# Will this change to a Trainium2 kernel pass its check?

The kernel runs 3 model parts in a row (bertl, olmo1, exaone) on the 8 cores of one Trainium2 chip. It is written with Tile and Bass and kept as a source tree under src/, which a build step joins into one file. The check builds it, runs it in the instruction-level simulator with the race detector on, and compares the outputs with a reference. The source before the change passes.

## The change

~~~diff
--- a/src/olmo1/plan.py
+++ b/src/olmo1/plan.py
@@ -34,7 +34,7 @@
         *ring(bf, "o_act", 3, (3 * P,), "ab", "gb3"),
     ]
     for s in range(SLICES):
-        out += [bf(f"o_w{n}.{s}", (KD, KF * P // SLICES), ("a1", "qa", "qb", "ab")[s], f"gb{s}") for n in "gu"]
+        out += [bf(f"o_w{n}.{s}", (KD, KF * P // SLICES), ("a1", "qb", "qb", "ab")[s], f"gb{s}") for n in "gu"]
     for g, (q, n, f, d) in enumerate((("d1", "qb", "ga", "da"), ("qa", "ab", "gb0", "db"))):
         out += [
             *norms.plan(f"o_n1.{g}", ROWS, 2, q, q),
--- a/src/schedule.py
+++ b/src/schedule.py
@@ -26,7 +26,7 @@
 from src.olmo1 import norm as o_norm
 from src.olmo1 import plan as o_plan
 STAGES = ["start", "q0", "q1", "a1", "u0", "d0", "u1", "d1", "qa", "qb", "ab", "ga", "da", "gb0", "gb1", "gb2", "gb3", "db", "tail"]
-RINGS = {"mm": [0, 1, 2], "up": [0, 1, 2, 5], "ln": [3, 4], "pv": [5], "sc": [3, 4], "tp": [6, 7], "l3": [5, 6, 7]}
+RINGS = {"mm": [0, 1, 2], "up": [0, 1, 2, 5], "ln": [5], "pv": [5], "sc": [3, 4], "tp": [6, 7], "l3": [5, 6, 7]}
 IN_ORDER = {ENG.PE, ENG.Activation, ENG.DVE, ENG.Pool, ENG.SP}
 def plan():
     return inbox.plan("start", "tail") + consts.plan("start", "tail") + b_plan.buffers() + o_plan.buffers() + e_plan.buffers()
@@ -72,7 +72,7 @@
     norm0, project1, norm1 = b_oproj.finish(cx, 0), b_oproj.project(cx, 1), b_oproj.finish(cx, 1)
     lead(norm0, 1)
     cx.enter("u0")
-    drain(norm0, project1)
+    drain(project1, norm0)
     lead(norm1, 1)
     drain(o_load.turn_tables(cx))
     fold = o_load.fold_qkv_weights(cx)
@@ -97,19 +97,20 @@
         lead(stage, 1)
     cx.enter("qa")
     qkv0 = o_entry.qkv(cx, 0)
+    f1, n1 = b_finish.run(cx, 1), o_entry.norm(cx, 1)
+    lead(f1, 2)
     lead(qkv0, 1)
     o_load.o_weights(cx)
-    o_load.gate_weights(cx, 1)
+    lead(qkv0, 6)
+    lead(n1, 1)
     drain(qkv0)
-    f1, n1 = b_finish.run(cx, 1), o_entry.norm(cx, 1)
-    lead(f1, 2)
-    lead(n1, 1)
     cx.enter("qb")
     a0 = o_attention.run(cx, (0,))
     lead(a0, 1)
     drain(n1, a0)
     qkv1, norm0 = o_entry.qkv(cx, 1), o_norm.run(cx, 0)
     lead(qkv1, 4)
+    o_load.gate_weights(cx, 1)
     o_load.gate_weights(cx, 2)
     lead(qkv1, 2)
     lead(norm0, 2)
~~~

## Review

The diff moves f1, n1 and gate_weights(cx, 1) in the stages qa and qb, swaps drain(norm0, project1) and shrinks ring ln to bank 5. This read takes src/schedule.py from line 26 to line 105 to see how stages, lead and drain are used. What order of generator steps do the hunks leave?

~~~text
$ cat -n src/schedule.py | sed -n '26,105p'
26	from src.olmo1 import norm as o_norm
27	from src.olmo1 import plan as o_plan
28	STAGES = ["start", "q0", "q1", "a1", "u0", "d0", "u1", "d1", "qa", "qb", "ab", "ga", "da", "gb0", "gb1", "gb2", "gb3", "db", "tail"]
29	RINGS = {"mm": [0, 1, 2], "up": [0, 1, 2, 5], "ln": [3, 4], "pv": [5], "sc": [3, 4], "tp": [6, 7], "l3": [5, 6, 7]}
30	IN_ORDER = {ENG.PE, ENG.Activation, ENG.DVE, ENG.Pool, ENG.SP}
31	def plan():
32	    return inbox.plan("start", "tail") + consts.plan("start", "tail") + b_plan.buffers() + o_plan.buffers() + e_plan.buffers()
33	def run(tc, ins, outs):
34	    with ExitStack() as stack:
35	        cx = Ctx(tc, ins, outs, stack, plan(), STAGES, RINGS)
36	        cx.y0 = [tc.nc.dram_tensor(f"y0_{s}", [CORES, 48, 1024], BF16) for s in range(2)]
37	        cx.y1 = tc.nc.dram_tensor("y1_0", [CORES, 16, 2048], BF16)
38	        drams = [d[:, :, :] for d in [*cx.y0, cx.y1]]
39	        stack.enter_context(exchange.opened(cx, inbox.SIZES, drams, 80))
40	        stack.enter_context(tc.manual_schedule(engines=IN_ORDER))
41	        first_layer(cx)
42	        second_layer(cx)
43	        both_last(cx)
44	def first_layer(cx):
45	    scalar, vector = cx.nc.scalar.copy, cx.nc.vector.tensor_copy
46	    act.want(cx, act.EXP)
47	    warm(cx, 7)
48	    consts.build(cx)
49	    b_load.first(cx)
50	    b_load.o_weights(cx)
51	    o_load.qkv_weights(cx)
52	    b_load.ffn_weights(cx)
53	    o_load.tables(cx)
54	    o_load.vectors(cx)
55	    cx.core = cx.nc.gpsimd.partition_id()
56	    b_load.residuals(cx, 0)
57	    b_load.residuals(cx, 1)
58	    consts.build_mine(cx)
59	    o_load.constants(cx)
60	    cx.enter("q0")
61	    qkv0 = b_qkv.run(cx, 0)
62	    lead(qkv0, 3)
63	    b_load.vectors(cx, "qvec", vector)
64	    drain(qkv0)
65	    cx.enter("q1")
66	    weave(b_attention.run(cx, 0), b_qkv.run(cx, 1))
67	    cx.enter("a1")
68	    drain(b_attention.run(cx, 1))
69	    o_load.gate_weights(cx, 0)
70	    b_load.vectors(cx, "fvec", scalar)
71	    drain(b_oproj.project(cx, 0))
72	    norm0, project1, norm1 = b_oproj.finish(cx, 0), b_oproj.project(cx, 1), b_oproj.finish(cx, 1)
73	    lead(norm0, 1)
74	    cx.enter("u0")
75	    drain(norm0, project1)
76	    lead(norm1, 1)
77	    drain(o_load.turn_tables(cx))
78	    fold = o_load.fold_qkv_weights(cx)
79	    scalar(cx.new("o_vec")[:], cx.t["o_vec16"][:])
80	    lead(fold, 2)
81	    up0 = b_ffn.up(cx, 0)
82	    lead(up0, 2)
83	    drain(norm1)
84	    drain(up0)
85	    cx.enter("d0")
86	    weave(b_ffn.down(cx, 0, ("dve", "act")), some(fold, 3))
87	    cx.enter("u1")
88	    up1 = b_ffn.up(cx, 1)
89	    weave(some(up1, 3), fold)
90	    drain(b_oproj.residual(cx, 0), b_oproj.residual(cx, 1), up1)
91	    act.want(cx, act.EXP)
92	def second_layer(cx):
93	    f0, n0 = b_finish.run(cx, 0), o_entry.norm(cx, 0)
94	    cx.enter("d1")
95	    d1 = b_ffn.down(cx, 1, ("act", "act"))
96	    for stage in (f0, d1, f0, n0, d1, n0, d1):
97	        lead(stage, 1)
98	    cx.enter("qa")
99	    qkv0 = o_entry.qkv(cx, 0)
100	    lead(qkv0, 1)
101	    o_load.o_weights(cx)
102	    o_load.gate_weights(cx, 1)
103	    drain(qkv0)
104	    f1, n1 = b_finish.run(cx, 1), o_entry.norm(cx, 1)
105	    lead(f1, 2)
~~~

Line 75 drains norm0 before project1 today, and lines 100 to 105 run qkv0 before f1 and n1; the change puts project1 before the rest of norm0, f1 before qkv0, and n1's first step between lead(qkv0, 6) and drain(qkv0). The diff also changes the o_wg.1 and o_wu.1 start stage in src/olmo1/plan.py. Which buffers does that plan declare, and from which stage to which do they live?

~~~text
$ cat -n src/olmo1/plan.py | sed -n '1,62p'
1	from src.common import norms
2	from src.common.arena import bf, f32, ring
3	from src.common.dims import CORES, OWN, P
4	from src.olmo1.config import D, GROUPS, HALF, HEADS, KD, KF, KHALF, QKV, SLICES, T, TILES, own
5	VEC = {"lo": 0, "hi": KHALF, "g_m": 2 * KHALF}
6	NVEC = 2 * KHALF + KD
7	ROWS = 3 * OWN
8	def buffers():
9	    out = [
10	        bf("o_wlo", (KHALF, QKV), "start", "u1"),
11	        bf("o_whi", (KHALF, QKV), "start", "u1"),
12	        bf("o_wqkv", (KHALF, QKV), "u0", "qb"),
13	        *ring(bf, "o_fold", 4, (QKV,), "u0", "u1"),
14	        bf("o_wo", (HEADS, D), "qa", "ab"),
15	        *ring(bf, "o_wdown", 2, (KF // 2, D), "ab", "db"),
16	        bf("o_vec16", (NVEC,), "start", "u0"),
17	        f32("o_vec", (NVEC,), "q0", "gb0"),
18	        *[bf(f"o_{n}16", (TILES, P), "start", "u0") for n in ("cos", "sin")],
19	        *[bf(f"o_{n}", (T,), "u0", "qb") for n in ("cos", "sin")],
20	        bf("o_swap", (P,), "start", "qb"),
21	        bf("o_mask", (P,), "start", "ab"),
22	        *ring(bf, "o_raw", 3, (3 * P,), "qa", "qb"),
23	        *[x for n in ("o_turn", "o_scaled") for x in ring(bf, n, 2, (3 * P,), "qa", "qb")],
24	        bf("o_qT", (HEADS, T), "qa", "ab"),
25	        bf("o_kT", (HEADS, T), "qa", "ab"),
26	        bf("o_v", (TILES, HEADS * P), "qa", "ab"),
27	        *[x for n in ("o_raw_p", "o_p") for x in ring(bf, n, 3, (T,), "qb", "ab")],
28	        *ring(f32, "o_col", 4, (3,), "qb", "ab"),
29	        *ring(bf, "o_pT", 3, (TILES, P), "qb", "ab"),
30	        *ring(bf, "o_mix", 2, (HEADS, P), "qb", "ab"),
31	        *ring(bf, "o_part", 8, (512,), "qb", "ab"),
32	        *ring(bf, "o_sum", 8, (512,), "da", "db"),
33	        bf("o_rows", (3, D), "gb3", "tail", OWN),
34	        *ring(bf, "o_act", 3, (3 * P,), "ab", "gb3"),
35	    ]
36	    for s in range(SLICES):
37	        out += [bf(f"o_w{n}.{s}", (KD, KF * P // SLICES), ("a1", "qa", "qb", "ab")[s], f"gb{s}") for n in "gu"]
38	    for g, (q, n, f, d) in enumerate((("d1", "qb", "ga", "da"), ("qa", "ab", "gb0", "db"))):
39	        out += [
40	            *norms.plan(f"o_n1.{g}", ROWS, 2, q, q),
41	            bf(f"o_n.{g}", (HALF,), q, q, ROWS),
42	            bf(f"o_nT.{g}", (KHALF, own(g)), q, q),
43	            *norms.plan(f"o_n2.{g}", own(g), 4, n, f),
44	            bf(f"o_m.{g}", (D,), n, f, own(g)),
45	            bf(f"o_x16.{g}", (D,), n, "gb3" if g else "da", own(g)),
46	            bf(f"o_hT.{g}", (KD, own(g)), n, f),
47	            bf(f"o_hid.{g}", (KF, len(GROUPS[g]) * P), f if g else "ab", d),
48	        ]
49	    return out
50	def normed_in(cx, g, half):
51	    n = CORES * KHALF * own(g) // 2
52	    tile = cx.t[("in_n", "in_s0")[g]]
53	    return tile[:, half * n : (half + 1) * n].rearrange("p (r k t) -> p r k t", r=CORES, k=KHALF // 2)
54	def hidden_tiles(cx, g):
55	    return [cx.t[n] for n in (("in_n",), ("in_s0", "in_s1"))[g]]
56	def hidden_in(cx, g, k):
57	    tiles = hidden_tiles(cx, g)
58	    per = KD // len(tiles)
59	    view = tiles[k // per].rearrange("p (r k t) -> p r k t", r=CORES, k=per)
60	    return view[:, :, k % per, :]
61	def y1_in(cx, j):
62	    return cx.t[("in_s0", "in_s1", "in_n")[j - 1]][:, :D]
~~~

Lines 37, 40 to 42 of src/olmo1/plan.py give o_wg.1 and o_wu.1 the start qa, and o_n1.1, o_n.1 and o_nT.1 a life in qa alone. Besides those tiles, the ring ln from the diff moves from banks 3 and 4 to bank 5. Which code draws banks from which ring over the whole of src?

~~~text
$ grep -rnE '"(ln|pv|up|sc|l3|tp|mm)"|RINGS|rings|def (psum|bank|enter|new|lead|drain|weave|some)|\.bank\(|tile_wait|tile_pool' src
src/olmo1/norm.py:15:        banks = side_by_side(cx, ("tp", "mm")[g], rows, per)
src/olmo1/finish.py:14:        bank = cx.bank("mm", [OWN, 512])
src/olmo1/attention.py:10:        live[i, h] = scores = cx.bank("sc", [P, (i + 1) * P])
src/olmo1/attention.py:28:            live[i] = cx.bank("pv", [P, HEADS, P])
src/olmo1/attention.py:44:        cx.pipe.copy("project", ("dve", "act")[n % 2], cx.bank("mm", [P, 512]), pairs, part[:], [mix, cx.t["o_wo"]], part)
src/olmo1/ffn.py:22:            cx.pipe.run(f"gate_{n}", engine, cx.bank("mm", [P, width]), pairs, evacuate, [w, *hidden_tiles(cx, g)], results)
src/olmo1/ffn.py:37:        cx.pipe.copy("down", ("dve", "act")[n % 2], cx.bank("mm", [P, 512]), pairs, part[:], used, part)
src/olmo1/load.py:23:        bank = cx.bank("tp", [P, TILES, P], dtype=src.dtype)
src/olmo1/entry.py:33:        banks = [cx.bank("up", [P, width]) for _ in "qkv"]
src/olmo1/entry.py:60:    swapped = cx.bank("sc", [P, width])
src/bertl/finish.py:9:    norm, banks = Layer(cx, f"b_n2.{s}"), side_by_side(cx, "ln", MINE, 2)
src/bertl/attention.py:10:    mix, out = cx.new(f"b_mix.{s}"), cx.bank("pv", [P, N])
src/bertl/attention.py:14:        live[h, i] = scores = cx.bank("sc", [P, N])
src/bertl/ffn.py:9:    banks = [cx.bank("up", [P, N]) for _ in range(KF)]
src/bertl/ffn.py:29:    cx.pipe.run("up", "act", bank, pairs, evacuate, [t["b_wup"], inbox], [hid, t["b_fvec"]], first=False)
src/bertl/ffn.py:38:            cx.pipe.copy("down", engines[n], cx.bank("mm", [P, HALF]), pairs, part[:], used, part)
src/bertl/qkv.py:14:        bank = cx.bank("mm", [P, N])
src/bertl/qkv.py:18:    bank = cx.bank("mm", [P, TILES, P])
src/bertl/oproj.py:8:    cx.live["b_ln", s] = norm, banks = Layer(cx, f"b_n1.{s}"), side_by_side(cx, "mm", MINE, 2)
src/schedule.py:29:RINGS = {"mm": [0, 1, 2], "up": [0, 1, 2, 5], "ln": [3, 4], "pv": [5], "sc": [3, 4], "tp": [6, 7], "l3": [5, 6, 7]}
src/schedule.py:35:        cx = Ctx(tc, ins, outs, stack, plan(), STAGES, RINGS)
src/schedule.py:164:    e_load.gate_weights(cx, "up")
src/common/arena.py:44:    def __init__(self, tc, stack, bufs, stages, rings):
src/common/arena.py:51:        self.rings, self.turn, self.count = rings, dict.fromkeys(rings, 0), 0
src/common/arena.py:53:    def enter(self, stage):
src/common/arena.py:60:    def new(self, name):
src/common/arena.py:68:    def bank(self, role, shape, dtype=F32):
src/common/arena.py:69:        ring = self.rings[role]
src/common/order.py:1:def drain(*stages):
src/common/order.py:5:def weave(*stages):
src/common/order.py:9:def lead(stage, pieces):
src/common/order.py:12:def some(stage, pieces):
src/common/matmul.py:11:        bank = cx.bank(role, [P, 512])
src/common/matmul.py:21:    bank = cx.bank("mm", [P, 512])
src/common/matmul.py:29:        bank = cx.bank("tp", [P, per, tokens], dtype=BF16)
src/common/context.py:12:    def __init__(self, tc, ins, outs, stack, bufs, stages, rings):
src/common/context.py:16:        self.arena = Arena(tc, stack, bufs, stages, rings)
src/common/context.py:19:    def new(self, name):
src/common/context.py:22:    def bank(self, role, shape, **kw):
src/common/context.py:23:        return self.arena.bank(role, shape, **kw)
(56 lines in all)
~~~

The listing shows that ring ln is drawn in src/bertl/finish.py line 9 through side_by_side, that up is drawn in src/olmo1/entry.py line 33, and that src/common/arena.py line 68 hands banks out. How does the arena place a tile, end its life at a stage, and pick a bank when its previous tile is still in use?

~~~text
$ cat -n src/common/arena.py | sed -n '1,80p'
1	from dataclasses import dataclass
2	from src.common.dims import BF16, F32, P
3	SBUF_BYTES = 212480
4	BANK_BYTES = 2048
5	ALIGN = 64
6	POWERS = (0.25, 0.5, 0.75, 1, 1.25, 1.5, 2, 3)
7	@dataclass
8	class Buf:
9	    name: str
10	    free: tuple
11	    dtype: object
12	    first: str
13	    last: str
14	    parts: int = P
15	    offset: int = -1
16	    @property
17	    def nbytes(self):
18	        n = 4 if self.dtype == F32 else 2
19	        for d in self.free:
20	            n *= d
21	        return -(-n // ALIGN) * ALIGN
22	def pack(bufs, stages):
23	    at = {s: i for i, s in enumerate(stages)}
24	    life = lambda b: at[b.last] - at[b.first] + 1
25	    tries = [fit(sorted(bufs, key=lambda b: -(b.nbytes**p) * life(b) ** q), at) for p in POWERS for q in (0, *POWERS)]
26	    top, offsets = min(tries, key=lambda x: x[0])
27	    for b in bufs:
28	        b.offset = offsets[b.name]
29	    return top
30	def fit(order, at):
31	    placed, offsets = [], {}
32	    for b in order:
33	        lo, hi = at[b.first], at[b.last]
34	        assert lo <= hi, b.name
35	        pos = 0
36	        for start, end in sorted((s, e) for s, e, first, last in placed if first <= hi and lo <= last):
37	            if pos + b.nbytes <= start:
38	                break
39	            pos = max(pos, end)
40	        offsets[b.name] = pos
41	        placed.append((pos, pos + b.nbytes, lo, hi))
42	    return max(end for _, end, _, _ in placed), offsets
43	class Arena:
44	    def __init__(self, tc, stack, bufs, stages, rings):
45	        self.plan = {b.name: b for b in bufs}
46	        assert len(self.plan) == len(bufs), "two buffers of one name"
47	        used = pack(bufs, stages)
48	        assert used <= SBUF_BYTES, f"the plan needs {used} bytes a partition"
49	        self.sbuf = stack.enter_context(tc.sbuf_pool(name="arena", bufs=1))
50	        self.psum = stack.enter_context(tc.psum_pool(name="banks", bufs=1))
51	        self.rings, self.turn, self.count = rings, dict.fromkeys(rings, 0), 0
52	        self.stages, self.stage = stages, 0
53	    def enter(self, stage):
54	        assert self.stages.index(stage) >= self.stage, stage
55	        self.stage = self.stages.index(stage)
56	    def alive(self, name):
57	        b = self.plan[name]
58	        assert self.stages.index(b.first) <= self.stage <= self.stages.index(b.last), (name, self.stages[self.stage])
59	        return b
60	    def new(self, name):
61	        b = self.alive(name)
62	        return self.sbuf.tile([b.parts, *b.free], b.dtype, offset=b.offset, name=name)
63	    def slot(self, name):
64	        turn = self.turn.setdefault(name, 0)
65	        self.turn[name] += 1
66	        count = sum(n.rpartition(".")[0] == name for n in self.plan)
67	        return self.new(f"{name}.{turn % count}")
68	    def bank(self, role, shape, dtype=F32):
69	        ring = self.rings[role]
70	        at = ring[self.turn[role] % len(ring)]
71	        self.turn[role] += 1
72	        self.count += 1
73	        size = 4 if dtype == F32 else 2
74	        for d in shape[1:]:
75	            size *= d
76	        assert size <= BANK_BYTES, shape
77	        return self.psum.tile(shape, dtype, offset=at * BANK_BYTES, name=f"{role}{self.count}")
78	def ring(make, name, slots, *rest):
79	    return [make(f"{name}.{i}", *rest) for i in range(slots)]
80	def bf(name, free, first, last, parts=P):
~~~

The earlier listing for the rings shows that src/bertl/finish.py line 9 draws the banks of ring ln through side_by_side, and that src/common/matmul.py line 11 calls cx.bank for a role. How many banks does one such call draw, and which tiles share a bank?

~~~text
$ cat -n src/common/matmul.py | sed -n '1,50p'
1	from src.common.dims import BF16, P
2	def accumulate(cx, out, pairs, first=True, last=True):
3	    end = len(pairs) - 1
4	    for i, (lhsT, rhs) in enumerate(pairs):
5	        cx.last_pe = ins = cx.nc.tensor.matmul(out, lhsT, rhs, start=first and i == 0, stop=last and i == end)
6	    return ins
7	def side_by_side(cx, role, rows, chunks):
8	    stride = 32 if rows <= 32 else 64
9	    outs = []
10	    while len(outs) < chunks:
11	        bank = cx.bank(role, [P, 512])
12	        outs += [bank[at : at + rows, :] for at in range(0, P, stride)]
13	    return outs[:chunks]
14	def accumulate_chunks(cx, outs, steps):
15	    for i, (lhsT, rhs) in enumerate(steps):
16	        for n, out in enumerate(outs):
17	            cx.last_pe = cx.nc.tensor.matmul(out, lhsT, rhs(n), start=i == 0, stop=i == len(steps) - 1)
18	def warm(cx, n):
19	    zero = cx.new("warm")
20	    cx.nc.vector.memset(zero[:], 0.0)
21	    bank = cx.bank("mm", [P, 512])
22	    for i in range(n):
23	        cx.nc.tensor.matmul(bank[:], zero[:, :P], zero[:], start=i == 0, stop=i == n - 1)
24	def flip(cx, src, blocks, tokens, evacuate, group=8):
25	    per = min(blocks, 1024 // tokens, group)
26	    view = src.rearrange("t (p k) -> t k p", k=blocks)
27	    for k0 in range(0, blocks, per):
28	        n = min(per, blocks - k0)
29	        bank = cx.bank("tp", [P, per, tokens], dtype=BF16)
30	        for i in range(n):
31	            cx.nc.tensor.transpose(bank[:, i, :], view[:, k0 + i, :], cx.t["ident"][:tokens, :tokens])
32	        evacuate(bank[:, :n, :], k0, n)
~~~

Line 8 and lines 10 to 13 of src/common/matmul.py answer the draw: one bank gives slices at 32 or 64 partitions, so two chunks need one bank, and line 29 of src/schedule.py now puts both ln turns on bank 5, shared with up and pv. In src/bertl/finish.py, when does the generator draw, write and last read that bank?

~~~text
$ cat -n src/bertl/finish.py | sed -n '1,40p'
1	from src.bertl.config import EPS, HALF, MINE, TILES
2	from src.bertl.plan import part_in
3	from src.common.consts import fold_window
4	from src.common.dims import CORES, OWN
5	from src.common.matmul import accumulate_chunks, side_by_side
6	from src.common.norms import Layer
7	def run(cx, s):
8	    t = cx.t
9	    norm, banks = Layer(cx, f"b_n2.{s}"), side_by_side(cx, "ln", MINE, 2)
10	    halves = [slice(n * HALF, (n + 1) * HALF) for n in range(2)]
11	    steps = [(t["resid"][:], lambda n: t[f"b_x1.{s}"][:, halves[n]])]
12	    steps += [(fold_window(cx, j, MINE), lambda n, j=j: part_in(cx, s, j)[:, halves[n]]) for j in range(TILES)]
13	    accumulate_chunks(cx, banks, steps)
14	    for bank in banks:
15	        norm.feed(bank)
16	    yield
17	    norm.close(EPS)
18	    z, y0 = cx.new(f"b_z.{s}"), cx.new(f"b_y0.{s}")
19	    for at, bank in zip(halves, banks):
20	        norm.centre(z[:, at], bank, t["b_gm"][:, at])
21	    for at in halves:
22	        norm.scale(y0[:, at], z[:, at], t["b_bm"][:, at])
23	    yield
24	def output(cx, s):
25	    cx.ex.gather(cx.y0[s][:, :, :], cx.t[f"b_y0.{s}"][:], "R p n -> S R p n")
26	def store(cx, s):
27	    out = cx.outs[0].rearrange("(s j r i) n -> s j r i n", s=2, r=CORES, i=OWN)
28	    for j in range(TILES):
29	        cx.nc.sync.dma_start(out=out[s, j], in_=cx.y0[s][:, OWN * j : OWN * (j + 1), :])
~~~

The listing for the rings names src/olmo1/entry.py line 33 as a drawer of up and line 60 as a drawer of sc, and the diff puts f1 before qkv0 from that file and n1's first step between lead(qkv0, 6) and drain(qkv0). Which steps of norm and qkv draw, write and read banks and the tiles o_n1.1, o_n.1 and o_nT.1, and where do the yields stand?

~~~text
$ cat -n src/olmo1/entry.py | sed -n '1,80p'
1	from src.common.dims import ALU, CORES, OWN, P
2	from src.common.matmul import accumulate, flip
3	from src.common.norms import Layer
4	from src.common.softmax import turn
5	from src.olmo1.config import E, EPS, GROUPS, HEADS, KHALF, SCALE, own, span
6	from src.olmo1.plan import ROWS, normed_in
7	def norm(cx, g):
8	    nc, x = cx.nc, cx.t[f"b_y0.{g}"]
9	    norm = Layer(cx, f"o_n1.{g}")
10	    for i in range(2):
11	        norm.feed(x[:, i * 512 : (i + 1) * 512])
12	    norm.close(EPS)
13	    n, nT = cx.new(f"o_n.{g}"), cx.new(f"o_nT.{g}")
14	    norm.norm(n[:], x[:])
15	    yield
16	    def out(bank, k0, c):
17	        nc.vector.tensor_copy(nT[:, k0 : k0 + c, :], bank[:, :, ROWS - own(g) :])
18	        cx.ex.gather(normed_in(cx, g, k0 // c), nT[:, k0 : k0 + c, :], "R p k t -> S p R k t")
19	    flip(cx, n, KHALF, ROWS, out, group=KHALF // 2)
20	    yield
21	def by_sender(ap):
22	    return ap.rearrange("p (j r i) -> p r j i", r=CORES, i=OWN)
23	def gathered(ap):
24	    return ap.rearrange("p (r j i) -> p r j i", r=CORES, i=OWN)
25	def qkv(cx, g):
26	    nc, t, at = cx.nc, cx.t, span(g)
27	    if g == 0:
28	        for n in ("o_qT", "o_kT", "o_v"):
29	            cx.new(n)
30	    width = at.stop - at.start
31	    late = []
32	    for h in range(HEADS):
33	        banks = [cx.bank("up", [P, width]) for _ in "qkv"]
34	        for half in range(2):
35	            every = normed_in(cx, g, half)
36	            for part, (n, scale) in enumerate((("o_qT", SCALE), ("o_kT", 1.0), ("o_v", 1.0))):
37	                cols = slice((part * HEADS + h) * E, (part * HEADS + h + 1) * E)
38	                pairs = [(t["o_wqkv"][:, half * KHALF // 2 + k, cols], every[:, :, k, :]) for k in range(KHALF // 2)]
39	                accumulate(cx, banks[part][:], pairs, first=half == 0, last=half == 1)
40	                if half:
41	                    raw = cx.arena.slot("o_raw")[:, :width]
42	                    nc.scalar.mul(by_sender(raw), gathered(banks[part]), scale)
43	                    late.append((n, raw, h))
44	                yield
45	                if len(late) > 1:
46	                    place(cx, g, *late.pop(0))
47	    place(cx, g, *late.pop(0))
48	    yield
49	def place(cx, g, n, raw, h):
50	    t, at = cx.t, span(g)
51	    if n == "o_v":
52	        tiles = slice(GROUPS[g][0], GROUPS[g][-1] + 1)
53	        turn(cx, raw, t[n][:, tiles, h * E : (h + 1) * E], len(GROUPS[g]), cx.nc.scalar.copy)
54	    else:
55	        rotate(cx, raw, t[n][:, h, at], at)
56	def rotate(cx, raw, dst, at):
57	    v, t = cx.nc.vector, cx.t
58	    width = at.stop - at.start
59	    turned, scaled = (cx.arena.slot(n)[:, :width] for n in ("o_turn", "o_scaled"))
60	    swapped = cx.bank("sc", [P, width])
61	    cx.nc.tensor.matmul(swapped[:], t["o_swap"][:], raw, start=True, stop=True)
62	    v.tensor_tensor(scaled, raw, t["o_cos"][:, at], ALU.mult)
63	    v.tensor_tensor(turned, swapped[:], t["o_sin"][:, at], ALU.mult)
64	    v.tensor_tensor(dst, scaled, turned, ALU.add)
~~~

Lines 9 to 22 of src/bertl/finish.py show the ln bank drawn and last read within two steps, so f1 is done with bank 5 before line 33 of src/olmo1/entry.py draws up; lines 17 to 19 there put the read of o_n.1 in n1's second step. Swapping norm0 and project1 remains. Which mm banks do norm0 and project1 use, and when are they read, per src/bertl/oproj.py?

~~~text
$ cat -n src/bertl/oproj.py | sed -n '1,60p'
1	from src.bertl.config import EPS, HALF, KD, MINE, PARTS
2	from src.bertl.plan import VEC, mix_in, x1_in
3	from src.common.dims import ACT, ALU, CORES
4	from src.common.matmul import accumulate_chunks, flip, side_by_side
5	from src.common.norms import Layer
6	def project(cx, s):
7	    t, mix = cx.t, mix_in(cx, s)
8	    cx.live["b_ln", s] = norm, banks = Layer(cx, f"b_n1.{s}"), side_by_side(cx, "mm", MINE, 2)
9	    at = lambda n: slice(n * HALF, (n + 1) * HALF)
10	    steps = [(t["resid"][:], lambda n: t[f"b_xown.{s}"][:, at(n)])]
11	    steps += [(mix[:, r, :], lambda n, r=r: t["b_wo"][:, r, at(n)]) for r in range(CORES)]
12	    accumulate_chunks(cx, banks, steps)
13	    for bank in banks:
14	        norm.feed(bank)
15	    yield
16	def finish(cx, s):
17	    nc, t = cx.nc, cx.t
18	    norm, banks = cx.live.pop(("b_ln", s))
19	    norm.close(EPS)
20	    norm.shift()
21	    normed, x1T = cx.new(f"b_n.{s}"), cx.new(f"b_x1T.{s}")
22	    norm.norm(normed[:, :HALF], banks[0])
23	    norm.norm_act(normed[:, HALF:], banks[1])
24	    yield
25	    def out(bank, k0, n):
26	        for k in range(k0, k0 + n):
27	            gain, bias = (t["b_fvec"][:, VEC[c] + k : VEC[c] + k + 1] for c in ("g_a", "b_a"))
28	            if k % 2:
29	                nc.vector.tensor_scalar(x1T[:, k, :], bank[:, k - k0, :], gain, bias, ALU.mult, ALU.add)
30	            else:
31	                nc.scalar.activation(x1T[:, k, :], bank[:, k - k0, :], ACT.Identity, bias=bias, scale=gain)
32	        cx.ex.gather(x1_in(cx, s, k0 // n), x1T[:, k0 : k0 + n, :], "R p k t -> S p R k t")
33	    flip(cx, normed, KD, MINE, out, group=KD // PARTS)
34	    yield
35	def residual(cx, s):
36	    v, t, x1 = cx.nc.vector, cx.t, cx.t[f"b_x1.{s}"][:MINE, :]
37	    v.tensor_tensor(x1, t[f"b_n.{s}"][:], t["b_ga"][:], ALU.mult)
38	    v.tensor_tensor(x1, x1, t["b_ba"][:], ALU.add)
39	    yield
~~~

Line 8 of src/bertl/oproj.py shows project1 drawing one mm bank of three; norm0's bank is last read at lines 22 and 23, before line 24 yields, so the swap overwrites no live bank. n1 still reads o_n.1 in qb, after the diff's lead(a0, 1). Which tiles does a0's first step, src/olmo1/attention.py, allocate there under the changed packing?

~~~text
$ cat -n src/olmo1/attention.py | sed -n '1,48p'
1	from src.common import softmax
2	from src.common.dims import P
3	from src.common.matmul import accumulate
4	from src.common.order import pipeline
5	from src.olmo1.config import E, HEADS
6	from src.olmo1.plan import part_in
7	def run(cx, tiles):
8	    nc, t, live = cx.nc, cx.t, {}
9	    def score(i, h):
10	        live[i, h] = scores = cx.bank("sc", [P, (i + 1) * P])
11	        at = slice(i * P, (i + 1) * P)
12	        nc.tensor.matmul(scores[:], t["o_qT"][:, h, at], t["o_kT"][:, h, : at.stop], start=True, stop=False)
13	        nc.tensor.matmul(scores[:, at], t["ident"][:], t["o_mask"][:], start=False, stop=True)
14	    def exp(i, h):
15	        raw, col = cx.arena.slot("o_raw_p"), cx.arena.slot("o_col")
16	        softmax.exp(cx, live[i, h][:], raw[:, : (i + 1) * P], col)
17	        live[i, h] = raw, col
18	    def divide(i, h):
19	        prob, (raw, col) = cx.arena.slot("o_p"), live[i, h]
20	        softmax.divide(cx, prob[:, : (i + 1) * P], raw[:, : (i + 1) * P], col)
21	        live[i, h] = prob
22	    def turn(i, h):
23	        probT = cx.arena.slot("o_pT")
24	        softmax.turn(cx, live[i, h], probT[:, : i + 1, :], i + 1, (nc.vector.tensor_copy, nc.scalar.copy)[h])
25	        live[i, h] = probT
26	    def mixing(i, h):
27	        if h == 0:
28	            live[i] = cx.bank("pv", [P, HEADS, P])
29	        accumulate(cx, live[i][:, h, :], [(t["o_v"][:, k, h * E : (h + 1) * E], live[i, h][:, k, :]) for k in range(i + 1)])
30	        if h == HEADS - 1:
31	            mix = cx.arena.slot("o_mix")
32	            nc.vector.tensor_copy(mix[:], live[i][:])
33	            live[i] = mix
34	    def output(i, h):
35	        if h == HEADS - 1:
36	            project(cx, i, live[i])
37	    units = [(i, h) for i in tiles for h in range(HEADS)]
38	    yield from pipeline(units, (0, score), (0, exp), (1, divide), (2, turn), (3, mixing), (4, output))
39	def project(cx, j, mix):
40	    for n in range(4):
41	        part = cx.arena.slot("o_part")
42	        at = slice(n * 512, (n + 1) * 512)
43	        pairs = [(mix[:, h, :], cx.t["o_wo"][:, h, at]) for h in range(HEADS)]
44	        cx.pipe.copy("project", ("dve", "act")[n % 2], cx.bank("mm", [P, 512]), pairs, part[:], [mix, cx.t["o_wo"]], part)
45	        cx.ex.scatter(part_in(cx, j)[:, at], part[:], "R (S i) n -> S (R i) n")
~~~

Lines 10, 15 and 38 of src/olmo1/attention.py show a0 drawing an sc bank, o_raw_p and o_col in its opening step; whether the repack lays these on o_n.1 is open. Line 29 of src/bertl/ffn.py, printed in the bank listing, hands up banks to cx.pipe.run. Is up1's use of bank 5 over when f0 draws bank 5, and how many steps has down?

~~~text
$ cat -n src/bertl/ffn.py | sed -n '1,45p'
1	from src.bertl.config import HALF, KD, KF, N, PARTS, TILES
2	from src.bertl.plan import VEC, part_in, x1_in
3	from src.common.act import GELU, activation, want
4	from src.common.dims import ACT, CORES, OWN, P
5	from src.common.matmul import accumulate
6	def up(cx, s):
7	    t, hid = cx.t, cx.new(f"b_hid.{s}")
8	    w = t["b_wup"].rearrange("p k (m f) -> p k f m", f=KF)
9	    banks = [cx.bank("up", [P, N]) for _ in range(KF)]
10	    per = KD // PARTS
11	    for part in range(PARTS):
12	        x1 = x1_in(cx, s, part)
13	        for f, bank in enumerate(banks):
14	            pairs = [(w[:, part * per + k, f, :], x1[:, :, k, :]) for k in range(per)]
15	            if part < PARTS - 1:
16	                accumulate(cx, bank[:], pairs, first=part == 0, last=False)
17	            else:
18	                gelu(cx, bank, pairs, t[f"in_s{s}"], hid, f)
19	                yield
20	        if part < PARTS - 1:
21	            yield
22	def gelu(cx, bank, pairs, inbox, hid, f):
23	    t = cx.t
24	    bias = t["b_fvec"][:, VEC["b_up"] + f : VEC["b_up"] + f + 1]
25	    by_owner = hid[:, f, :].rearrange("p (j r i) -> p r j i", r=CORES, i=OWN)
26	    turned = lambda b: b.rearrange("p (r j i) -> p r j i", r=CORES, i=OWN)
27	    want(cx, GELU)
28	    evacuate = lambda b: activation(cx, by_owner, turned(b), ACT.Gelu_apprx_tanh, bias=bias)
29	    cx.pipe.run("up", "act", bank, pairs, evacuate, [t["b_wup"], inbox], [hid, t["b_fvec"]], first=False)
30	def down(cx, s, engines):
31	    t = cx.t
32	    for j in range(TILES):
33	        for n in range(2):
34	            part = cx.arena.slot("b_part")
35	            at = slice(n * HALF, (n + 1) * HALF)
36	            pairs = [(t[f"b_hid.{s}"][:, f, j * P : (j + 1) * P], t["b_wdown"][:, f, at]) for f in range(KF)]
37	            used = [t[f"b_hid.{s}"], t["b_wdown"]]
38	            cx.pipe.copy("down", engines[n], cx.bank("mm", [P, HALF]), pairs, part[:], used, part)
39	            cx.ex.scatter(part_in(cx, s, j)[:, at], part[:], "R (S i) n -> S (R i) n")
40	        yield
~~~

Lines 7 to 29 of src/bertl/ffn.py do not end the question: the four up banks go through cx.pipe.run, whose waits are not shown; down yields once per tile at line 40. The moved f1, n1, project1 and gate_weights also rest on exchange and queue order. Where does src/common define pipe, gather and scatter, and which semaphore waits do they issue?

~~~text
$ grep -rnE 'class |def (run|copy|gather|scatter|opened|take|flush|feed|close|centre|scale|norm|send|_[a-z]+)|wait_ge|then_inc|semaphore|critical|wait_for|add_dep|remote|dma_start|next\(|for .* in stage' src/common
src/common/arena.py:8:class Buf:
src/common/arena.py:43:class Arena:
src/common/home.py:4:def send(cx, slot, in_, landed):
src/common/home.py:13:        cc.remote_dma(slot(rank), in_, remote_sem=sem, **route)
src/common/pipe.py:2:class Pipe:
src/common/pipe.py:4:        self.cx, alloc, nc = cx, cx.tc.alloc_semaphore, cx.nc
src/common/pipe.py:6:    def run(self, name, engine, bank, pairs, evacuate, operands, results, **how):
src/common/pipe.py:9:        with self.cx.tc.tile_critical(name=name, done=done) as section:
src/common/pipe.py:10:            accumulate(self.cx, bank[:], pairs, **how).then_inc(pe, 1)
src/common/pipe.py:11:            queue.wait_ge(pe, 1)
src/common/pipe.py:12:            evacuate(bank).then_inc(copied, 1)
src/common/pipe.py:14:    def copy(self, name, engine, bank, pairs, out, operands, result):
src/common/stream.py:7:class Stream:
src/common/stream.py:10:        self.sems = [cx.tc.alloc_semaphore(f"load{i}") for i in range(RING)]
src/common/stream.py:15:            ins = self.paced.ins if hasattr(self.paced, "then_inc") else self.paced
src/common/stream.py:21:        with self.cx.tc.tile_critical(name="load_" + name.replace(".", "_"), done={(sem, 16 * len(parts)): [t[:]]}) as section:
src/common/stream.py:25:                self.cx.nc.sync.dma_start(out=t[at], in_=src, max_dma_last_dim=SHORT if short else None).then_inc(sem, 16)
src/common/order.py:2:    for s in stages:
src/common/order.py:8:        left = [s for s in left if next(s, left) is not left]
src/common/order.py:11:        next(stage, None)
src/common/order.py:14:        yield next(stage, None)
src/common/consts.py:33:    nc.gpsimd.dma_start(out=store[:, :], in_=cx.t["ident"][:])
src/common/consts.py:34:    nc.gpsimd.dma_start(out=mine[:], in_=store[bass.ds(cx.core * OWN, OWN), :])
src/common/exchange.py:3:class Exchange:
src/common/exchange.py:6:    def _send(self, out, in_, **how):
src/common/exchange.py:8:        inc = self.cc.remote_dma_broadcast_einops(out, in_, remote_sem=sem, **how)
src/common/exchange.py:10:    def gather(self, out, in_, pattern):
src/common/exchange.py:12:    def scatter(self, out, in_, pattern):
src/common/exchange.py:15:def opened(cx, inboxes, drams, sems):
src/common/context.py:4:class Tiles(dict):
src/common/context.py:11:class Ctx:
src/common/norms.py:9:class Layer:
src/common/norms.py:12:    def feed(self, chunk):
src/common/norms.py:15:    def close(self, eps):
src/common/norms.py:20:    def centre(self, out, chunk, gain):
src/common/norms.py:22:    def scale(self, out, chunk, bias):
src/common/norms.py:24:    def norm(self, out, chunk):
src/common/norms.py:29:    def norm_act(self, out, chunk):
~~~

Lines 9 to 12 of src/common/pipe.py put matmul, wait and evacuation in one section, so up1 at line 90 of src/schedule.py leaves no evacuation of bank 5 for after f0; waits of src/common/exchange.py were not shown. The delayed gate load likely runs through src/common/stream.py. How does that file pace a load and reuse its load semaphores and sync queue?

~~~text
$ cat -n src/common/stream.py | sed -n '1,40p'
1	from concourse import mybir
2	from src.common.dims import P
3	RING = 12
4	SHORT = 512
5	def rows(ap, k):
6	    return ap.rearrange("(p k) n -> p k n", p=P, k=k)
7	class Stream:
8	    def __init__(self, cx):
9	        self.cx, self.turn, self.paced = cx, 0, None
10	        self.sems = [cx.tc.alloc_semaphore(f"load{i}") for i in range(RING)]
11	    def pace(self, section):
12	        if self.cx.last_pe is not None and self.paced is not self.cx.last_pe:
13	            self.paced = self.cx.last_pe
14	            info = mybir.DependencyInfo(mybir.DependencyClass.Sync, mybir.DependencyReason.DATA)
15	            ins = self.paced.ins if hasattr(self.paced, "then_inc") else self.paced
16	            self.cx.tc.add_manual_dep(section, ins.name, info, reason="pace")
17	    def load(self, name, *parts, short=True):
18	        t = self.cx.t[name] if name in self.cx.t else self.cx.new(name)
19	        sem = self.sems[self.turn % RING]
20	        self.turn += 1
21	        with self.cx.tc.tile_critical(name="load_" + name.replace(".", "_"), done={(sem, 16 * len(parts)): [t[:]]}) as section:
22	            self.pace(section)
23	            for part in parts:
24	                at, src = part if isinstance(part, tuple) else ((slice(None),), part)
25	                self.cx.nc.sync.dma_start(out=t[at], in_=src, max_dma_last_dim=SHORT if short else None).then_inc(sem, 16)
26	        return t
27	def columns(cx, name, at, vecs):
28	    parts = []
29	    for n, vec in vecs.items():
30	        k = vec.shape[0] // P
31	        parts.append(((slice(None), slice(at[n], at[n] + k)), vec.rearrange("(p k) -> p k", p=P)))
32	    return cx.stream.load(name, *parts)
~~~

Lines 11 to 26 of src/common/stream.py answer the load question: each load takes the next of 12 semaphores, and it is paced on the last recorded PE work unless there is none or an earlier load was the last to be paced and on that same work; gate_weights 1 still precedes gate_weights 2. The src/common/exchange.py waits and the o_raw_p.0 placement after repacking were not shown and stay open; a pass is weighed as likely. Does the check on the changed kernel end in a pass?

## Verdict

1. The change puts ln on bank 5, swaps norm0 and project1, moves f1 ahead of qkv0 and n1's first step to after seven steps of qkv0, and delays the o_wg.1 and o_wu.1 load to qb.
2. Bank 5: matmul.py lines 8 to 13 need one bank for two chunks, likely with MINE at most 64. Pipe.run evacuates in one section (pipe.py lines 9 to 12), and schedule.py line 90 drains up1 before f0. finish.py lines 9 to 22 end each use of the bank before qkv0 draws up. Closed on these lines.
3. The swap: oproj.py lines 18 to 24 read norm0's mm bank before its first yield, and project1 draws one bank at line 8. Closed for banks.
4. Exchange: n1's gather stays in its second step (entry.py lines 15 to 20), drained in qb after qkv0; the x1 gather moves behind project1. The printed sends keep their sequence. Waits in exchange.py were not read; open, but likely not weakened.
5. Gate load: stream.py lines 19 to 26 keep load order, and o_wg.1 now starts after n1 is drained. Closed for the gate load.
6. The risk that weighs most: repacking may lay o_raw_p.0, allocated in a0's first step, on o_n.1, which n1 reads afterwards. Offsets were not computed; open. The total against 212480 bytes is also open, though shorter lives likely fit. The outcome is likely a pass.

Forecast: passes.

## The check

~~~text
tile_stack_bertl_olmo1_exaone.py: 41 modules, 1577 lines
Relative error of output 0 in the simulator: 4.131e-03
Relative error of output 1 in the simulator: 7.411e-03
Relative error of output 2 in the simulator: 1.084e-02
1 passed
~~~

## What the pass rests on

The check printed a pass, so bank 5 and the other open points raised no error. On the lines read, ending f1 before qkv0 reaches bank 5 carries the ln bank's safety. Lines 9 of src/bertl/ffn.py and 32 to 33 of src/olmo1/entry.py draw up banks by KF and HEADS: which values do these have in src, MINE included?

~~~text
$ grep -rnE '^ *[A-Z0-9_, ]*\b(KF|HEADS|MINE|TILES|PARTS|OWN|KHALF|CORES)\b[A-Z0-9_, ]* = ' src
src/olmo1/config.py:3:TILES = T // P
src/olmo1/config.py:5:HEADS = 2
src/olmo1/config.py:10:KHALF = KD // 2
src/olmo1/config.py:12:KF = F // CORES // P
src/bertl/config.py:5:TILES = N // P
src/bertl/config.py:6:MINE = TILES * OWN
src/bertl/config.py:11:KF = F // CORES // P
src/bertl/config.py:13:PARTS = 4
src/common/dims.py:3:CORES = 8
src/common/dims.py:11:OWN = P // CORES
src/exaone/config.py:7:KF = F // CORES // P
src/exaone/config.py:9:HEADS = G + 1
~~~

That listing gives HEADS as 2 in src/olmo1/config.py line 5, MINE as TILES times OWN, and KF in src/bertl/config.py line 11 as F // CORES // P, without F. Which value of F does src/bertl/config.py hold, and so which up bank do the eight turns or fewer of up0 and up1 leave for qkv0?

~~~text
$ cat -n src/bertl/config.py | sed -n '1,16p'
1	from src.common.dims import ALL, CORES, OWN, P
2	T, D, F = 768, 1024, 4096
3	SEGMENTS = 2
4	N = T // SEGMENTS
5	TILES = N // P
6	MINE = TILES * OWN
7	E = 64
8	SCALE = 0.125
9	EPS = 1e-5
10	KD = D // P
11	KF = F // CORES // P
12	HALF = D // 2
13	PARTS = 4
14	SPEC = {
15	    "bertl_w_q": (None, ALL), "bertl_w_k": (None, ALL), "bertl_w_v": (None, ALL),
16	    "bertl_b_q": (ALL,), "bertl_b_k": (ALL,), "bertl_b_v": (ALL,),
~~~

Line 77 of src/common/arena.py places a bank by an explicit offset on a pool, so lib/concourse decides what a later read of an overlapped bank meets. Which lines of lib/concourse/tile.py and its neighbours name the release of a tile, the wait for a slot, and overlap?

~~~text
$ grep -rnE 'waiting for tile slot|tile slot|release.*(overlap|offset)|overlap.*(tile|releas)|potentially conflicting|manual_schedule' lib/concourse
(library or docs, not printed)
~~~

F is 4096 and CORES 8, with P likely 128: KF is 4, up0 and up1 take 8 turns of a ring of 4, qkv0's first head takes banks 0, 1, 2 and its second opens on bank 5. The grep pointed to line 667 of lib/concourse/tile_rust.pyi for manual_schedule. How does it treat engine order and slot waits?

~~~text
$ cat -n lib/concourse/tile_rust.pyi | sed -n '655,715p'
(library or docs, not printed)
~~~

Lines 667 to 669 of lib/concourse/tile_rust.pyi give only the signature with an engines argument, so engine order and slot waits were not shown there. If f1's second step moves behind qkv0, engine order decides whether waits close a circle. Which engines do feed, close and centre of Layer in src/common/norms.py use on the bank?

~~~text
$ cat -n src/common/norms.py | sed -n '1,40p'
1	from src.common.act import activation
2	from src.common.arena import f32
3	from src.common.dims import ACT, ALU
4	def plan(name, rows, chunks, first, last):
5	    return [f32(f"{name}_bn", (chunks, 6), first, last, rows), f32(f"{name}_st", (5,), first, last, rows)]
6	def inverse_root(cx, out, var):
7	    activation(cx, out, var, ACT.Ln)
8	    activation(cx, out, out, ACT.Exp, scale=-0.5)
9	class Layer:
10	    def __init__(self, cx, name):
11	        self.cx, self.bn, self.st, self.fed = cx, cx.new(f"{name}_bn"), cx.new(f"{name}_st"), 0
12	    def feed(self, chunk):
13	        self.cx.nc.vector.bn_stats(self.bn[:, self.fed, :], chunk)
14	        self.fed += 1
15	    def close(self, eps):
16	        v, st = self.cx.nc.vector, self.st
17	        v.bn_aggr(st[:, 0:2], self.bn[:])
18	        v.tensor_scalar(st[:, 2:3], st[:, 1:2], eps, None, ALU.add)
19	        inverse_root(self.cx, st[:, 3:4], st[:, 2:3])
20	    def centre(self, out, chunk, gain):
21	        self.cx.nc.vector.scalar_tensor_tensor(out, chunk, self.st[:, 0:1], gain, ALU.subtract, ALU.mult)
22	    def scale(self, out, chunk, bias):
23	        self.cx.nc.vector.scalar_tensor_tensor(out, chunk, self.st[:, 3:4], bias, ALU.mult, ALU.add)
24	    def norm(self, out, chunk):
25	        self.cx.nc.vector.tensor_scalar(out, chunk, self.st[:, 0:1], self.st[:, 3:4], ALU.subtract, ALU.mult)
26	    def shift(self):
27	        v, st = self.cx.nc.vector, self.st
28	        v.scalar_tensor_tensor(st[:, 4:5], st[:, 0:1], -1.0, st[:, 3:4], ALU.mult, ALU.mult)
29	    def norm_act(self, out, chunk):
30	        self.cx.nc.scalar.activation(out, chunk, ACT.Identity, bias=self.st[:, 4:5], scale=self.st[:, 3:4])
~~~

The lines of src/common/norms.py put feed, close's bn_aggr and centre on the vector engine, and close's root on activation. f1's centre would then stand behind the rotations of qkv0's second head, src/olmo1/entry.py lines 62 to 64, if f1's second step came after the drain. Does moving that one step make the build or the run fail?

The order guards bank 5: both steps of f1 stand before qkv0, so centre has read the ln bank before qkv0's second head draws up on bank 5 (turn 8 after up0 and up1, then banks 0, 1, 2 for the first head). With f1's second step after drain(qkv0), the PE must likely wait for centre to free bank 5, while centre stands in order on the vector engine behind rotations that need the PE's later matmuls. Tile's scheduler should find the cycle and refuse the build.

~~~diff
--- a/src/schedule.py
+++ b/src/schedule.py
@@ -98,12 +98,13 @@
     cx.enter("qa")
     qkv0 = o_entry.qkv(cx, 0)
     f1, n1 = b_finish.run(cx, 1), o_entry.norm(cx, 1)
-    lead(f1, 2)
+    lead(f1, 1)
     lead(qkv0, 1)
     o_load.o_weights(cx)
     lead(qkv0, 6)
+    drain(qkv0)
+    lead(f1, 1)
     lead(n1, 1)
-    drain(qkv0)
     cx.enter("qb")
     a0 = o_attention.run(cx, (0,))
     lead(a0, 1)
~~~

Deadlock at the build: Tile's scheduler likely reports a wait for a tile slot on the up bank at bank 5, held by the ln bank of f1, and the eight cores never run.

~~~text
tile_stack_bertl_olmo1_exaone.py: 41 modules, 1578 lines
E   concourse.bass_interp.DeadlockException: Deadlock detected!
E   Tile up81_1290 (needed by I-1293, InstMatmult from src/common/matmul.py:5) is waiting for a slot of tag 'offset=10240 bytes=2048 bufs=1 align_bytes=32' of pool 'banks' (bufs=1); all of that tag's slots are held by ln75_1223.
E   If the tiles on a line above must be live at the same time, raise bufs= for their tag or give some of them another tag.
E   If tiles on the same bytes must be live at the same time, give one of them other bytes, for example with offset= or a larger ring window.
Core 0 deadlocked waiting for tile slot up81_1290 (space=PSUM, bytes=262144, tag=Some("offset=10240 bytes=2048 bufs=1 align_bytes=32_banks_98")) in I-1293
(cores stuck: [0]; every core's waits and its program are in check.log)
1 failed
~~~

## Why

In src/schedule.py the changed kernel runs both steps of f1 before qkv0. In src/bertl/finish.py the first step draws the ln bank, now bank 5, and the second reads it last, through centre; qkv0's second head later opens on bank 5. The broken run put f1's second step, and with it n1's first, behind drain(qkv0), and the build stopped: up81_1290 waited for the slot at offset 10240, bank 5, held by ln75_1223. There centre was written on the vector engine behind rotations fed by later PE matmuls. The runs do not isolate the swap of norm0 and project1, the later gate load, the repacking or the exchange waits. To carry away: the kernel passed with f1's two steps back to back, and deadlocked at the build with all of qkv0 between them and ln on bank 5.

Read before the verdict: src/schedule.py:26-105, src/olmo1/plan.py:1-62, src/common/arena.py:1-80, src/common/matmul.py:1-50, src/bertl/finish.py:1-40, src/olmo1/entry.py:1-80, src/bertl/oproj.py:1-60, src/olmo1/attention.py:1-48, src/bertl/ffn.py:1-45, src/common/stream.py:1-40.
